# Will this change to a Trainium2 kernel pass its check?

The kernel runs 3 model parts in a row (unet, rnnt, qwen05) on the 8 cores of one Trainium2 chip. It is written with Tile and Bass and kept as a source tree under src/, which a build step joins into one file. The check builds it, runs it in the instruction-level simulator with the race detector on, and compares the outputs with a reference. The source before the change passes.

## The change

~~~diff
--- a/src/common/groupnorm.py
+++ b/src/common/groupnorm.py
@@ -4,7 +4,7 @@
 def stats(k, s, parts, t):
     for i, part in enumerate(parts):
         s.dve.up(k.nc.vector.bn_stats(out=t.stats[:, i, :], in_=part))
-def run(k, s, parts, outs, t, gain, bias, func, pair, fill, pending=None):
+def run(k, s, parts, outs, t, gain, bias, func, bank, pending=None):
     nc, v, w, dve = k.nc, k.nc.vector, t.w, s.dve
     def then(inst):
         dve.wait(dve, dve.up(inst))
@@ -14,11 +14,8 @@
         then(v.tensor_add(w[:, 0:1], w[:, 0:1], pending))
     n = dve.up(v.scalar_tensor_tensor(out=w[:, 1:2], in0=w[:, 0:1], scalar=w[:, 0:1], in1=w[:, 1:2], op0=ALU.mult, op1=ALU.add))
     s.pe.wait(dve, n)
-    ps = pair[0:80, 1, 0:2]
+    ps = k.arena.banks(bank)[0:80, 0:2]
     dve.wait(s.pe, s.pe.up(nc.tensor.matmul(ps, lhsT=k.c.groups[:], rhs=w[:, 0:2], start=True, stop=True)))
-    for _ in range(fill[1]):
-        mm = nc.tensor.matmul(pair[:, 0, 0 : fill[0].shape[1]], lhsT=k.c.ident[:], rhs=fill[0], start=True, stop=True)
-    s.pe.up(mm)
     then(v.tensor_tensor(out=w[:, 2:4], in0=ps, in1=k.c.zero_eps[:], op=ALU.add))
     n = dve.up(v.scalar_tensor_tensor(out=w[:, 6:7], in0=w[:, 2:3], scalar=w[:, 2:3], in1=w[:, 3:4], op0=ALU.mult, op1=ALU.subtract, reverse1=True))
     s.pool.wait(dve, n)
--- a/src/schedule.py
+++ b/src/schedule.py
@@ -21,7 +21,7 @@
             qwen_tables.fixed(k, q)
         elif stage == "conv2":
             send(unet_load.third(k, u) + qwen_load.vectors(k, q))
-        elif stage == "norm3":
+        elif stage == "heads":
             qwen_tables.loaded(k, q)
         elif stage == "project":
             send(rnnt_load.first(k, r) + rnnt_load.second(k, r))
--- a/src/unet/config.py
+++ b/src/unet/config.py
@@ -6,6 +6,6 @@
 HEAD = 64
 LAST = 512
 MINE = 96
-FILL = (22, 32, 16)
+FILL = (18, 26, 20)
 GAINS = ("g_r1", "b_r1", "b_c1c", "time", "g_r2", "b_r2", "b_c2c", "g_at", "b_at", "b_o")
 
--- a/src/unet/layer.py
+++ b/src/unet/layer.py
@@ -15,10 +15,10 @@
     during("conv2")
     norms.third(k, p, pairs[1])
     k.table("Exp")
-    during("norm3")
     project.run(k, p)
     during("project")
     heads.run(k, p)
+    during("heads")
     leave.run(k, p)
     leave.send(k, p)
 
--- a/src/unet/norms.py
+++ b/src/unet/norms.py
@@ -10,28 +10,33 @@
 def banks(pair):
     return [pair[0:80, b, 0 : cf.HALF] for b in range(2)]
 def fill(k, p, n):
-    return k.arena.pairs[3], (p.xs[:].rearrange("p n c -> p (n c)"), cf.FILL[n])
+    bank = k.arena.banks(6)
+    with order.section(k, pe=[p.xs, k.c.ident, k.arena.pairs[3]]) as s:
+        for _ in range(cf.FILL[n]):
+            mm = k.nc.tensor.matmul(bank[:, 0:480], lhsT=k.c.ident[:], rhs=p.xs[:].rearrange("p n c -> p (n c)"), start=True, stop=True)
+        s.pe.up(mm)
 def send(k, p, n):
     for t, out in enumerate(p.every[n % 2]):
         k.x.gather(out[:], p.h[t :: cf.KT, :], "R p t -> S (R p) t")
+    fill(k, p, n)
 def open_section(k, p, source, turned=()):
-    small = [*p.norm, k.arena.pairs[3], k.c.groups, k.c.zero_eps, k.c.ident, p.xs]
+    small = [*p.norm, k.arena.pairs[3], k.c.groups, k.c.zero_eps]
     return order.section(k, pe=[*small, *turned], dve=[*small, *source], pool=[p.w, k.c.neg_half], act=[p.w, *source])
 def first(k, p):
     pair = k.arena.pairs[0]
     ps = turn.view(pair[:, 0, :], 80, cf.T)
-    with open_section(k, p, [pair, p.pend], [p.rows]) as s:
+    with open_section(k, p, [pair, p.pend], [p.rows, k.c.ident]) as s:
         groupnorm.stats(k, s, halves(ps), p)
         s.dve.wait(s.dve, columns.to_columns(k, s, p.cols[:], p.rows[:], 7))
         s.dve.up(k.nc.vector.tensor_add(p.pend[:], p.col["b_c1c"], p.col["time"]))
-        groupnorm.run(k, s, halves(ps), halves(p.h), p, p.col["g_r1"], p.col["b_r1"], ACTF.Silu, *fill(k, p, 0))
+        groupnorm.run(k, s, halves(ps), halves(p.h), p, p.col["g_r1"], p.col["b_r1"], ACTF.Silu, 7)
     send(k, p, 0)
     with order.section(k, dve=[pair, p.x]) as s:
         s.dve.up(k.nc.vector.tensor_copy(p.x[:], ps))
 def second(k, p, pair):
     with open_section(k, p, [pair, p.pend]) as s:
         groupnorm.stats(k, s, banks(pair), p)
-        groupnorm.run(k, s, banks(pair), halves(p.h), p, p.col["g_r2"], p.col["b_r2"], ACTF.Silu, *fill(k, p, 1), pending=p.pend[:])
+        groupnorm.run(k, s, banks(pair), halves(p.h), p, p.col["g_r2"], p.col["b_r2"], ACTF.Silu, 7, pending=p.pend[:])
     send(k, p, 1)
 def third(k, p, pair):
     with open_section(k, p, [p.x, pair, p.res]) as s:
@@ -39,7 +44,7 @@
             s.dve.up(k.nc.vector.scalar_tensor_tensor(out=part, in0=conv, scalar=p.col["b_c2c"], in1=part, op0=ALU.add, op1=ALU.add))
         s.dve.own()
         groupnorm.stats(k, s, halves(p.x), p)
-        groupnorm.run(k, s, halves(p.x), halves(p.h), p, p.col["g_at"], p.col["b_at"], ACTF.Identity, *fill(k, p, 2))
+        groupnorm.run(k, s, halves(p.x), halves(p.h), p, p.col["g_at"], p.col["b_at"], ACTF.Identity, 7)
         s.act.up(k.nc.scalar.activation(
             out=p.res[:].rearrange("c r (n s) -> c n r s", s=16), in_=p.x[:].rearrange("c (n r s) -> c n r s", n=6, s=16),
             func=ACTF.Identity, bias=p.col["b_o"], scale=1.0))
~~~

## Review

The diff moves the filler matmuls out of groupnorm.run into norms.fill, which writes k.arena.banks(6), and moves qwen_tables.loaded from stage norm3 to stage heads. Which lines of src define or use arena.banks, arena.pairs, and the stage hooks?

~~~text
$ grep -rnE 'arena|during|qwen_tables|rnnt_load|qwen_load|unet_load' src
src/qwen05/down.py:5:    nc, ps = k.nc, k.arena.pairs[2 + i]
src/qwen05/layer.py:11:def run(k, p, weights, during):
src/qwen05/layer.py:18:            during(i, "columns")
src/qwen05/layer.py:31:        during(i, "first")
src/qwen05/layer.py:35:        during(i, "second")
src/qwen05/layer.py:40:        during(i, "third")
src/qwen05/tables.py:4:from src.common.arena import BF16
src/qwen05/tables.py:23:    nc, v, pairs = k.nc, k.nc.vector, k.arena.pairs
src/qwen05/tables.py:33:            ps = k.arena.banks(5 + n).bitcast(BF16)
src/qwen05/project.py:7:    nc, v, pairs, at = k.nc, k.nc.vector, k.arena.pairs, slice(h.g * cf.HALF, (h.g + 1) * cf.HALF)
src/qwen05/plan.py:1:from src.common.arena import BF16, F32
src/qwen05/plan.py:5:        put = k.arena.region(f"qwen weights {i}")
src/qwen05/plan.py:34:        put = k.arena.region("tables")
src/qwen05/plan.py:41:        put = k.arena.region("qwen work")
src/qwen05/plan.py:47:        first, slots = k.arena.region("qwen first"), k.arena.region("qwen slots")
src/qwen05/mixed.py:7:    nc, bank, turned, pair, n = k.nc, k.arena.pairs[2][:, 0, :], k.arena.pairs[2], k.arena.pairs[1], cf.ROWS
src/qwen05/columns.py:6:    nc, pairs = k.nc, (k.arena.pairs[0], k.arena.pairs[3])
src/qwen05/fold.py:5:    nc, pair = k.nc, k.arena.pairs[1]
src/qwen05/up.py:8:    pairs = [k.arena.pairs[(tiles.start + m) % 4] for m in range(len(hts))]
src/qwen05/heads.py:15:    pairs = k.arena.pairs
src/schedule.py:3:from src.qwen05 import load as qwen_load
src/schedule.py:5:from src.qwen05 import tables as qwen_tables
src/schedule.py:7:from src.rnnt import load as rnnt_load
src/schedule.py:10:from src.unet import load as unet_load
src/schedule.py:20:            send(unet_load.second(k, u))
src/schedule.py:21:            qwen_tables.fixed(k, q)
src/schedule.py:23:            send(unet_load.third(k, u) + qwen_load.vectors(k, q))
src/schedule.py:25:            qwen_tables.loaded(k, q)
src/schedule.py:27:            send(rnnt_load.first(k, r) + rnnt_load.second(k, r))
src/schedule.py:32:            send(qwen_load.attention(k, w[1], 1))
src/schedule.py:35:            send(qwen_load.mlp(k, w[1], 1)[:1])
src/schedule.py:37:            send(qwen_load.mlp(k, w[1], 1)[1:])
src/schedule.py:39:        send(unet_load.first(k, u))
src/schedule.py:42:        send(rnnt_load.third(k, r))
src/schedule.py:46:        send(qwen_load.attention(k, w[0], 0) + qwen_load.mlp(k, w[0], 0))
src/common/turn.py:1:from src.common.arena import BF16
src/common/arena.py:29:        self.slab = self.nc.alloc_sbuf_tensor("arena", [128, SIZE], mybir.dt.uint8)
src/common/arena.py:37:    def __init__(self, arena, at, end):
src/common/arena.py:38:        self.arena, self.at, self.end = arena, at, end
src/common/arena.py:45:        return self.arena.nc.alloc_sbuf_tensor_at(name, list(shape), dtype, offset=self.arena.base + at)
(85 lines in all)
~~~

The list (40 of 85 lines) shows the slab and the placing of tiles in src/common/arena.py, src/qwen05/tables.py line 33 using banks(5 + n) and src/schedule.py line 25 calling loaded. Where do the regions lie in the slab, which of them overlap, and which banks make up pairs[3]?

~~~text
$ cat -n src/common/arena.py | sed -n '1,70p'
1	from concourse import mybir
2	F32, BF16 = mybir.dt.float32, mybir.dt.bfloat16
3	BYTES = {F32: 4, BF16: 2}
4	BANK = 512
5	KB = 1024
6	SIZE = 207 * KB
7	REGIONS = {
8	    "consts": (0, 1.75),
9	    "tables": (1.75, 12.5),
10	    "unet weights": (12.5, 27.5),
11	    "rnnt rows": (12.5, 15.25),
12	    "qwen first": (15.25, 22.5),
13	    "rnnt weights": (27.5, 109),
14	    "unet gathers": (54, 62),
15	    "unet convs": (62, 67),
16	    "qwen weights 1": (27.5, 70.5),
17	    "qwen work": (70.75, 141.5),
18	    "unet work": (109, 145.5),
19	    "rnnt work": (109, 141.5),
20	    "rnnt vectors": (145.5, 151.5),
21	    "rnnt slots": (141.5, 151.75),
22	    "unet slots": (151.75, 161.75),
23	    "qwen weights 0": (162, 205),
24	    "qwen slots": (162, 190),
25	}
26	class Arena:
27	    def __init__(self, tc):
28	        self.nc = tc.nc
29	        self.slab = self.nc.alloc_sbuf_tensor("arena", [128, SIZE], mybir.dt.uint8)
30	        self.base = self.nc.sbuf_base - SIZE
31	        self.pairs = [self.nc.alloc_psum_tensor(f"banks{i}", [128, 2, BANK], F32) for i in range(4)]
32	    def banks(self, n):
33	        return self.pairs[n // 2][:, n % 2, :]
34	    def region(self, name):
35	        return Region(self, *(int(kb * KB) for kb in REGIONS[name]))
36	class Region:
37	    def __init__(self, arena, at, end):
38	        self.arena, self.at, self.end = arena, at, end
39	    def __call__(self, name, shape, dtype):
40	        size = BYTES[dtype]
41	        for n in shape[1:]:
42	            size *= n
43	        at, self.at = self.at, self.at + -(-size // 32) * 32
44	        assert at % 32 == 0 and self.at <= self.end, (name, self.at / KB, self.end / KB)
45	        return self.arena.nc.alloc_sbuf_tensor_at(name, list(shape), dtype, offset=self.arena.base + at)
~~~

Answer: pairs[3] holds banks 6 and 7; "qwen work" (70.75 to 141.5 KB) overlaps "unet work" (109 to 145.5) and "rnnt weights" (27.5 to 109). Hazard A: loaded, now at stage heads rather than norm3, could lie after the rnnt loads sent at stage project. In what order does src/schedule.py send and run these?

~~~text
$ cat -n src/schedule.py | sed -n '1,60p'
1	from src.common.kernel import Kernel
2	from src.qwen05 import layer as qwen_layer
3	from src.qwen05 import load as qwen_load
4	from src.qwen05 import plan as qwen_plan
5	from src.qwen05 import tables as qwen_tables
6	from src.rnnt import layer as rnnt_layer
7	from src.rnnt import load as rnnt_load
8	from src.rnnt import plan as rnnt_plan
9	from src.unet import layer as unet_layer
10	from src.unet import load as unet_load
11	from src.unet import plan as unet_plan
12	MOVES = 49
13	def run(tc, ins, outs):
14	    k = Kernel(tc, ins, outs)
15	    u, r, q = unet_plan.Plan(k), rnnt_plan.Plan(k), qwen_plan.Plan(k)
16	    w = [qwen_plan.Weights(k, i) for i in range(2)]
17	    send = k.stream.send
18	    def in_unet(stage):
19	        if stage == "conv1":
20	            send(unet_load.second(k, u))
21	            qwen_tables.fixed(k, q)
22	        elif stage == "conv2":
23	            send(unet_load.third(k, u) + qwen_load.vectors(k, q))
24	        elif stage == "norm3":
25	            qwen_tables.loaded(k, q)
26	        elif stage == "project":
27	            send(rnnt_load.first(k, r) + rnnt_load.second(k, r))
28	    def in_qwen(i, stage):
29	        if i == 0 and stage == "columns":
30	            rnnt_layer.send(k, r)
31	        elif i == 0 and stage == "first":
32	            send(qwen_load.attention(k, w[1], 1))
33	            k.store(1, r.slots, range(4))
34	        elif i == 0 and stage == "second":
35	            send(qwen_load.mlp(k, w[1], 1)[:1])
36	        elif i == 0 and stage == "third":
37	            send(qwen_load.mlp(k, w[1], 1)[1:])
38	    with tc.manual_schedule(), k.x.open(u.shared + r.shared + q.shared, MOVES):
39	        send(unet_load.first(k, u))
40	        k.table("Silu")
41	        unet_layer.run(k, u, in_unet)
42	        send(rnnt_load.third(k, r))
43	        k.table("Sigmoid")
44	        rnnt_layer.steps(k, r, u.y, u.yrows)
45	        k.table("Exp")
46	        send(qwen_load.attention(k, w[0], 0) + qwen_load.mlp(k, w[0], 0))
47	        k.store(0, u.slots, range(6))
48	        rnnt_layer.mlp(k, r, q.halves)
49	        qwen_layer.run(k, q, w, in_qwen)
50	        for h in q.halves:
51	            k.store(2, h.slots, h.tiles)
~~~

The diff moves qwen_tables.loaded, listed in src/qwen05/tables.py. Which tiles does loaded read and write, on which engines, and in which PSUM banks?

~~~text
$ cat -n src/qwen05/tables.py | sed -n '1,60p'
1	from concourse import mybir
2	from src.common import columns
3	from src.common import order
4	from src.common.arena import BF16
5	from src.qwen05 import config as cf
6	ALU = mybir.AluOpType
7	def fixed(k, p):
8	    g = k.nc.gpsimd
9	    with order.section(k, pool=[p.mask, p.perm, p.fold, k.c.ident, k.c.ident32, p.same]) as s:
10	        s.pool.up(g.memset(p.mask[:], 0.0))
11	        for b in range(4):
12	            s.pool.up(g.tensor_copy(p.perm[:, b * 32 : b * 32 + 32], k.c.ident[:, (b ^ 1) * 32 : (b ^ 1) * 32 + 32]))
13	        s.pool.up(g.memset(p.fold[:], 0.0))
14	        s.pool.up(g.tensor_copy(p.same[:], k.c.ident32[:, 0:16]))
15	        s.pool.own()
16	        for r in range(1, 8):
17	            s.pool.up(g.tensor_tensor(out=p.same[:], in0=p.same[:], in1=k.c.ident32[:, 16 * r : 16 * r + 16], op=ALU.add))
18	            s.pool.own()
19	        s.pool.up(g.affine_select(out=p.mask[:], in_=p.mask[:], pattern=[[-1, 128]], compare_op=ALU.is_ge, fill=cf.MASKED, base=0, channel_multiplier=1))
20	        for i in range(2):
21	            s.pool.up(g.tensor_copy(p.fold[:, i, 16 * i : 16 * i + 16], p.same[:]))
22	def loaded(k, p):
23	    nc, v, pairs = k.nc, k.nc.vector, k.arena.pairs
24	    dve = [p.cols, *p.angles, *p.angles4, p.cos, p.sin, *pairs[2:]]
25	    with order.section(k, pe=[p.rows, k.c.ident, *p.angles4, *pairs[2:]], dve=dve) as s:
26	        s.dve.wait(s.dve, columns.to_columns(k, s, p.cols[:], p.rows[:], 7))
27	        for i in (0, 2):
28	            s.dve.up(v.tensor_scalar_mul(p.cols[:, i : i + 1], p.cols[:, i : i + 1], 0.125))
29	        for n, (src, wide, out, signs) in enumerate(((p.angles[0], p.angles4[0], p.cos, (1, 1)), (p.angles[1], p.angles4[1], p.sin, (-1, 1)))):
30	            for b in range(4):
31	                count = s.dve.up(v.tensor_scalar_mul(wide[:, :, b, :], src[:], float(signs[b % 2])))
32	            s.pe.wait(s.dve, count)
33	            ps = k.arena.banks(5 + n).bitcast(BF16)
34	            for i in range(4):
35	                mm = nc.tensor.transpose(ps[:, i * 128 : i * 128 + 128], wide[:, i, :, :].rearrange("p b c -> p (b c)"), k.c.ident[:])
36	            s.dve.wait(s.pe, s.pe.up(mm))
37	            s.dve.up(v.tensor_copy(out[:], ps[:, 0:512]))
~~~

Answer: loaded reads p.rows and p.angles and writes p.cols, p.angles4, p.cos, p.sin, with PSUM banks 5 and 6 for the angles and bank number 7 passed to columns.to_columns; after the change it runs behind the send of rnnt_load.first and second (src/schedule.py line 27). Hazard A needs addresses. Which region and offset does src/qwen05/plan.py give those tiles?

~~~text
$ cat -n src/qwen05/plan.py | sed -n '1,65p'
1	from src.common.arena import BF16, F32
2	from src.qwen05 import config as cf
3	class Weights:
4	    def __init__(self, k, i):
5	        put = k.arena.region(f"qwen weights {i}")
6	        self.layer = i
7	        self.q, self.k, self.v = (put(f"q{i}_w{n}", [128, 7, 128], BF16) for n in "qkv")
8	        self.o = put(f"q{i}_wo", [128, 7, cf.C], BF16)
9	        self.gate, self.up = put(f"q{i}_wg", [128, 7, cf.HID], BF16), put(f"q{i}_wu", [128, 7, cf.HID], BF16)
10	        self.down = put(f"q{i}_wd", [128, 5, cf.C], BF16)
11	class Half:
12	    def __init__(self, put, first, slots, g):
13	        self.g, self.tiles = g, (2 * g, 2 * g + 1)
14	        name = lambda n: f"q{'ab'[g]}_{n}"
15	        self.x, self.h = put(name("x"), [cf.ROWS, cf.C], F32), put(name("h"), [cf.ROWS, cf.C], BF16)
16	        self.sq, self.norm = put(name("sq"), [cf.ROWS, cf.C], BF16), put(name("norm"), [cf.ROWS, 8], F32)
17	        self.hrows = [first(name(f"hrows{t}"), [128, cf.C], BF16) for t in range(2)]
18	        self.ht = put(name("ht"), [128, 7, cf.HALF], BF16)
19	        self.raw = [put(name(f"raw{i}"), [128, cf.HALF], BF16) for i in range(2)]
20	        self.t1 = [put(name(f"t1{i}"), [128, cf.HALF], BF16) for i in range(2)]
21	        self.t2 = [put(name(f"t2{i}"), [128, cf.HALF], BF16) for i in range(2)]
22	        self.q, self.k = put(name("q"), [128, cf.HALF], BF16), put(name("k"), [128, cf.HALF], BF16)
23	        self.v = put(name("v"), [128, 2, 128], BF16)
24	        self.soft = put(name("soft"), [128, 4, 4], F32)
25	        self.mix = [put(name(f"mix{t}"), [128, 128], BF16) for t in range(2)]
26	        self.mixes, self.mixt = put(name("mixes"), [cf.ROWS, 8, 128], BF16), put(name("mixt"), [128, 7, cf.ROWS], BF16)
27	        self.hid = put(name("hid"), [128, 5, cf.HALF], BF16)
28	        self.part = [put(name(f"part{t}"), [128, cf.C], BF16) for t in range(2)]
29	        self.parts = [put(name(f"parts{t}"), [128, cf.C], BF16) for t in range(2)]
30	        self.slots = slots(name("slots"), [cf.ROWS, 8, cf.C], BF16)
31	        self.shared = [*self.hrows, self.mixes, *self.parts, self.slots]
32	class Plan:
33	    def __init__(self, k):
34	        put = k.arena.region("tables")
35	        self.mask, self.perm = put("q_mask", [128, 128], BF16), put("q_perm", [128, 128], BF16)
36	        self.same, self.fold = put("q_same", [128, 16], F32), put("q_fold", [128, 2, cf.ROWS], BF16)
37	        self.cos, self.sin = put("q_cos", [128, cf.T], BF16), put("q_sin", [128, cf.T], BF16)
38	        self.gains = put("q_gains", [cf.ROWS, 4, cf.C], BF16)
39	        self.bv = put("q_bv", [128, 2, 128], BF16)
40	        self.rows, self.cols = put("q_rows", [4, 128], BF16), put("q_cols", [128, 4], F32)
41	        put = k.arena.region("qwen work")
42	        self.angles = [put(f"q_angle{i}", [128, 4, 32], BF16) for i in range(2)]
43	        self.angles4 = [put(f"q_angle4{i}", [128, 4, 4, 32], BF16) for i in range(2)]
44	        self.p = [put(f"q_p{i}", [128, 512], BF16) for i in range(2)]
45	        self.pt = [put(f"q_pt{i}", [128, 512], BF16) for i in range(2)]
46	        self.sg = [put(f"q_sg{i}", [128, cf.HALF], F32) for i in range(2)]
47	        first, slots = k.arena.region("qwen first"), k.arena.region("qwen slots")
48	        self.halves = [Half(put, first, slots, g) for g in range(2)]
49	        self.shared = [t for h in self.halves for t in h.shared]
~~~

The offsets of the tiles of loaded come from src/qwen05/plan.py. src/schedule.py line 27 sends rnnt_load.first and second ahead of loaded after the change. Which tiles do the region puts in src/rnnt name, and in what order and at what sizes?

~~~text
$ grep -rnE 'put\(|region\(|def (first|second|third)|load\(|return |put = |^[A-Z]+ = ' src/rnnt
src/rnnt/drive.py:5:ALU = mybir.AluOpType
src/rnnt/config.py:1:C = 640
src/rnnt/config.py:2:HALF = 320
src/rnnt/config.py:3:KT = 5
src/rnnt/config.py:4:SEQ = 16
src/rnnt/config.py:5:STEPS = 4
src/rnnt/config.py:6:ROWS = SEQ * STEPS
src/rnnt/config.py:7:GATES = 20
src/rnnt/config.py:8:GROUPS = ((0, 10), (10, 15), (15, 20))
src/rnnt/config.py:9:BANKS = ((3, 4, 5), (6, 7, 0))
src/rnnt/config.py:10:UP = 10
src/rnnt/config.py:11:EPS = 1e-5
src/rnnt/config.py:12:VECTORS = (("b_in", 20), ("b_mup", 10), ("g_m", 5), ("b_m", 5))
src/rnnt/lstm.py:5:ACTF = mybir.ActivationFunctionType
src/rnnt/lstm.py:6:def preload(k, p, i):
src/rnnt/lstm.py:10:    return mm
src/rnnt/lstm.py:16:    return mm
src/rnnt/lstm.py:22:        k.stream.open(preload(k, p, 0))
src/rnnt/lstm.py:30:                preload(k, p, i + 1)
src/rnnt/project.py:6:ALU = mybir.AluOpType
src/rnnt/plan.py:3:COUNT = sum(n for _, n in VECTORS)
src/rnnt/plan.py:6:        put = k.arena.region("rnnt weights")
src/rnnt/plan.py:7:        self.w_in, self.w_back = put("r_win", [128, 5, 2560], BF16), put("r_wback", [128, 5, 2560], BF16)
src/rnnt/plan.py:8:        self.w_o = put("r_wo", [128, 5, 640], BF16)
src/rnnt/plan.py:9:        self.w_up, self.w_down = put("r_wup", [128, 5, 1280], BF16), put("r_wdown", [128, 10, 640], BF16)
src/rnnt/plan.py:10:        put = k.arena.region("rnnt vectors")
src/rnnt/plan.py:11:        self.rows, self.cols = put("r_rows", [COUNT, 128], BF16), put("r_cols", [128, COUNT], F32)
src/rnnt/plan.py:12:        self.bias = put("r_bias", [64, 2, 640], BF16)
src/rnnt/plan.py:13:        self.hc = [put("r_h0", [16, 640], BF16), put("r_c0", [16, 640], BF16)]
src/rnnt/plan.py:14:        put = k.arena.region("rnnt rows")
src/rnnt/plan.py:15:        self.yrows, self.yout = put("r_yrows", [64, 640], BF16), put("r_yout", [64, 640], BF16)
src/rnnt/plan.py:16:        put = k.arena.region("rnnt work")
src/rnnt/plan.py:17:        self.state0, self.cell = put("r_state0", [128, 80], BF16), put("r_cell", [128, 80], F32)
src/rnnt/plan.py:18:        self.drive = put("r_drive", [128, 4, 20, 16], F32)
src/rnnt/plan.py:19:        self.sig, self.sigo = put("r_sig", [128, 160], F32), put("r_sigo", [128, 80], F32)
src/rnnt/plan.py:20:        self.cand, self.out = put("r_cand", [128, 80], F32), put("r_out", [128, 80], F32)
src/rnnt/plan.py:21:        self.fc, self.ig = put("r_fc", [128, 80], F32), put("r_ig", [128, 80], F32)
src/rnnt/plan.py:22:        self.trail = put("r_trail", [128, 5, 64], BF16)
src/rnnt/plan.py:23:        self.xb, self.x1 = put("r_xb", [64, 2, 320], F32), put("r_x1", [64, 2, 320], F32)
src/rnnt/plan.py:24:        self.stats, self.mv, self.w = put("r_stats", [64, 2, 6], F32), put("r_mv", [64, 2], F32), put("r_w", [64, 4], F32)
(50 lines in all)
~~~

Answer: q_angle at 70.75 to 71.25 KB (two of 256 bytes), q_angle4 at 71.25 to 73.25 (two of 1024), q_rows in "tables". r_win fills 27.5 to 52.5 KB and r_wback 52.5 to 77.5 (5*2560*2 bytes each), so r_wback covers angles and angles4. Does rnnt_load.first or second load r_wback, or does third?

~~~text
$ cat -n src/rnnt/load.py | sed -n '1,40p'
1	from src.common.stream import Load, whole
2	from src.rnnt.config import VECTORS
3	def matrix(w, source):
4	    rows = source[:, :].rearrange("(k p) c -> k p c", p=128)
5	    return [Load(w, w[:, t, :], rows[t]) for t in range(w.shape[1])]
6	def first(k, p):
7	    ins, loads, at = k.group("rnnt_"), [], 0
8	    for name, n in VECTORS:
9	        loads.append(Load(p.rows, p.rows[at : at + n, :], ins[name][:].rearrange("(m p) -> m p", p=128)))
10	        at += n
11	    for i, n in enumerate(("b_o", "b_mdown")):
12	        loads.append(Load(p.bias, p.bias[:, i, :], ins[n][:].partition_broadcast(64)))
13	    loads += [whole(t, ins[n][:, :]) for t, n in zip(p.hc, ("h0", "c0"))]
14	    return loads + matrix(p.w_in, ins["w_in"])
15	def second(k, p):
16	    return matrix(p.w_back, k.group("rnnt_")["w_back"])
17	def third(k, p):
18	    ins = k.group("rnnt_")
19	    return [x for w, n in ((p.w_o, "w_o"), (p.w_up, "w_mup"), (p.w_down, "w_mdown")) for x in matrix(w, ins[n])]
~~~

Answer: second loads r_wback in five slices of 5 KB; t=3 spans 67.5 to 72.5 KB and covers q_angle0 and q_angle1. That load is now sent before loaded reads the angles. How does src/common/stream.py, imported at line 1 of src/rnnt/load.py, order a sent load against readers and writers of aliased bytes?

~~~text
$ cat -n src/common/stream.py | sed -n '1,70p'
1	from typing import NamedTuple
2	RING = 12
3	class Load(NamedTuple):
4	    tensor: object
5	    out: object
6	    source: object
7	def whole(tensor, source):
8	    return Load(tensor, tensor[:], source)
9	class Stream:
10	    def __init__(self, k):
11	        self.tc, self.queue = k.tc, k.nc.sync
12	        self.ring = [k.tc.alloc_semaphore(f"load{i}") for i in range(RING)]
13	        self.gate, self.opened, self.turn = k.tc.alloc_semaphore("gate"), 0, 0
14	    def open(self, inst):
15	        inst.then_inc(self.gate, 1)
16	        self.opened += 1
17	    def send(self, loads):
18	        done, counts = {}, {}
19	        with self.tc.tile_critical(done=done):
20	            if self.opened:
21	                self.queue.wait_ge(self.gate, self.opened)
22	            for load in loads:
23	                sem = self.ring[self.turn % RING]
24	                self.turn += 1
25	                if counts.get(sem):
26	                    self.queue.wait_ge(sem, counts[sem])
27	                self.queue.dma_start(out=load.out, in_=load.source).then_inc(sem, 16)
28	                counts[sem] = counts.get(sem, 0) + 16
29	                done.setdefault((sem, counts[sem]), []).append(load.tensor[:])
~~~

src/qwen05/tables.py imports order from src/common, and line 25 opens order.section on p.rows, angles4 and pairs, without naming p.angles elsewhere than in dve. How does the section order these tiles, by name or by bytes, and does it check for overwritten contents?

~~~text
$ cat -n src/common/order.py | sed -n '1,75p'
1	from contextlib import contextmanager
2	class Line:
3	    def __init__(self, tc, engine, name):
4	        self.engine, self.sem, self.n = engine, tc.alloc_semaphore(name), 0
5	    def up(self, inst):
6	        inst.then_inc(self.sem, 1)
7	        self.n += 1
8	        return self.n
9	    def wait(self, other, n):
10	        if n > 0:
11	            self.engine.wait_ge(other.sem, n)
12	    def own(self):
13	        self.wait(self, self.n)
14	class Lines:
15	    def __init__(self, tc):
16	        nc = tc.nc
17	        self.pe, self.act, self.dve = Line(tc, nc.tensor, "pe"), Line(tc, nc.scalar, "act"), Line(tc, nc.vector, "dve")
18	        self.pool = Line(tc, nc.gpsimd, "pool")
19	        self.early = []
20	    def finished(self, line, n, *tensors):
21	        self.early.append((line, n, tensors))
22	@contextmanager
23	def section(k, **uses):
24	    done, lines = {}, k.lines
25	    lines.early = []
26	    for name in uses:
27	        getattr(lines, name).n = 0
28	    with k.tc.tile_critical(done=done):
29	        yield lines
30	        for line, n, tensors in [(getattr(lines, e), getattr(lines, e).n, t) for e, t in uses.items()] + lines.early:
31	            done.setdefault((line.sem, n), []).extend(t[:] for t in tensors)
~~~

Answer: Stream.send issues dma_start on nc.sync inside tile_critical and order.section also uses tile_critical with a done map; neither file compares bytes, so the order of aliased tensors across two sections is left to Tile. In lib/concourse, how does tile_critical order aliased tensors made by alloc_sbuf_tensor_at, and is a read of bytes now held by another tensor reported?

~~~text
$ grep -rnE 'def tile_critical|def alloc_sbuf_tensor_at|overlap|alias|[Uu]ninit|unwritten|another tensor|stale|owner' lib/concourse
(library or docs, not printed)
~~~

The hits include lib/concourse/tile_rust.pyi line 849, tile_critical, and lines 1074 and 1076, which only count aliased tensor pairs and hazards. Do pages in docs state whether Tile orders two named tensors at the same bytes, and what the simulator reports for a read of the replaced one?

~~~text
$ grep -rnE 'alloc_sbuf_tensor_at|same bytes|overlapping (tensor|bytes|address)|another tensor|tensor_alias|tile_critical.*(order|wait|done|tensor)|[Uu]ninitiali[sz]ed|unwritten' docs
(library or docs, not printed)
~~~

Answer: docs/trainium-docs/programming-models/02-tile.md line 154 says that, outside the body of a critical section and at its edges, Tile handles two tensors that alloc_sbuf_tensor_at put on shared bytes under different names as if their accesses were overlapping ones to a single tensor. loaded and the load stand in separate sections, so a missing wait is not the hazard; the contents are. Which outcome follows: does the simulator in lib/concourse report a read of bytes that a different tensor has since written?

~~~text
$ grep -rnE 'another tensor|other tensor.s|different tensor|not written|never written|last writer|last wrote|overwritten by|[Uu]ninitialized (read|memory|SBUF)|stale (read|data|bytes)|use.after.free|clobber' lib/concourse
(library or docs, not printed)
~~~

Answer: lib/concourse/bass_interp_rust.pyi line 462 describes an interpreter option, on by default, that raises when a read meets unwritten bytes or bytes of a different tensor. That settles the likely outcome of hazard A. Hazards still open are the filler's use of p.xs and the changed counts in groupnorm.run, whose surrounding lines were not read. Does the check stop at the angle read?

## Verdict

1. The change moves qwen_tables.loaded from stage norm3, before project.run, to stage heads, after heads.run. Stage project (src/schedule.py line 27) now sends rnnt_load.first and second ahead of it.
2. src/qwen05/plan.py lines 41-43 start "qwen work" at 70.75 KB: q_angle0 and q_angle1, 256 bytes each, end at 71.25 KB, and the two q_angle4 tiles end at 73.25 KB.
3. src/rnnt/plan.py lines 6-7 start at 27.5 KB: r_win takes 25 KB and r_wback lies at 52.5 to 77.5 KB. src/rnnt/load.py line 16 loads all of r_wback; its slice t=3, 67.5 to 72.5 KB, covers both angles.
4. Before, loaded consumed the angles before that load was issued. Now Tile's alias rule (02-tile.md line 154) orders loaded behind the load: no race, but the angle contents are gone.
5. src/qwen05/tables.py line 31 reads p.angles after r_wback replaced them. The simulator's default check (bass_interp_rust.pyi line 462) raises on a different tensor's bytes, likely before the damage to r_wback by angles4 shows as wrong values.
6. PSUM: the filler writes bank 6 and groupnorm.run uses bank 7, both in pairs[3] (src/common/arena.py lines 31-33); loaded lists pairs[2:]. Names are declared on both sides. The life of p.xs and the remaining counts in groupnorm.run were not read and stay open, with less weight.

Forecast: bad read.

## The check

~~~text
tile_stack_unet_rnnt_qwen05.py: 49 modules, 1258 lines
E   concourse.bass_interp.WorkerFailure: Worker process crashed during simulation: 2 (exit code 1), 3 (exit code 1), 4 (exit code 1), 5 (exit code 1), 6 (exit code 1), 7 (exit code 1), 8 (exit code 1)
E   Worker 2 raised RuntimeError: Attempt to read data for sbuf tensor timed_kernel/q_angle0_205 (id: 107) accessed memory that's potentially conflicting with
E     - timed_kernel/r_wback_165 (debug: Some(OpDebugInfo(OpDebugInfoData { op_name: None, tensorizer_id: None, filename: Some("tile_stack_unet_rnnt_qwen05.py"), lineno: Some(48), bass_funcname: Some("common_arena__Region.__call__"), kernel_name: Some("test_tile_stack_unet_rnnt_qwen05:timed_kernel"), 
E    [len(self.mem_ids) = 184]
E   caused by RuntimeError: in instruction I-1105: OpDebugInfo(OpDebugInfoData { op_name: None, tensorizer_id: None, filename: Some("tile_stack_unet_rnnt_qwen05.py"), lineno: Some(640), bass_funcname: Some("qwen05_tables__loaded"), kernel_name: Some("test_tile_stack_unet_rnnt_qwen05:timed_kernel"), 
E   (The other workers' errors are in this exception's `raised`, and on stderr.)
1 failed
~~~

## Finding the cause

The run answered bad read: q_angle0 is read in loaded while its bytes belong to r_wback, as the verdict said. The cure likely is to send rnnt_load.second only once loaded has run. How does src/unet/norms.py, the changed file, now end?

~~~text
$ cat -n src/unet/norms.py | sed -n '1,60p'
1	from concourse import mybir
2	from src.common import columns
3	from src.common import groupnorm
4	from src.common import order
5	from src.common import turn
6	from src.unet import config as cf
7	ALU, ACTF = mybir.AluOpType, mybir.ActivationFunctionType
8	def halves(t):
9	    return [t[:, 0 : cf.HALF], t[:, cf.HALF : cf.T]]
10	def banks(pair):
11	    return [pair[0:80, b, 0 : cf.HALF] for b in range(2)]
12	def fill(k, p, n):
13	    bank = k.arena.banks(6)
14	    with order.section(k, pe=[p.xs, k.c.ident, k.arena.pairs[3]]) as s:
15	        for _ in range(cf.FILL[n]):
16	            mm = k.nc.tensor.matmul(bank[:, 0:480], lhsT=k.c.ident[:], rhs=p.xs[:].rearrange("p n c -> p (n c)"), start=True, stop=True)
17	        s.pe.up(mm)
18	def send(k, p, n):
19	    for t, out in enumerate(p.every[n % 2]):
20	        k.x.gather(out[:], p.h[t :: cf.KT, :], "R p t -> S (R p) t")
21	    fill(k, p, n)
22	def open_section(k, p, source, turned=()):
23	    small = [*p.norm, k.arena.pairs[3], k.c.groups, k.c.zero_eps]
24	    return order.section(k, pe=[*small, *turned], dve=[*small, *source], pool=[p.w, k.c.neg_half], act=[p.w, *source])
25	def first(k, p):
26	    pair = k.arena.pairs[0]
27	    ps = turn.view(pair[:, 0, :], 80, cf.T)
28	    with open_section(k, p, [pair, p.pend], [p.rows, k.c.ident]) as s:
29	        groupnorm.stats(k, s, halves(ps), p)
30	        s.dve.wait(s.dve, columns.to_columns(k, s, p.cols[:], p.rows[:], 7))
31	        s.dve.up(k.nc.vector.tensor_add(p.pend[:], p.col["b_c1c"], p.col["time"]))
32	        groupnorm.run(k, s, halves(ps), halves(p.h), p, p.col["g_r1"], p.col["b_r1"], ACTF.Silu, 7)
33	    send(k, p, 0)
34	    with order.section(k, dve=[pair, p.x]) as s:
35	        s.dve.up(k.nc.vector.tensor_copy(p.x[:], ps))
36	def second(k, p, pair):
37	    with open_section(k, p, [pair, p.pend]) as s:
38	        groupnorm.stats(k, s, banks(pair), p)
39	        groupnorm.run(k, s, banks(pair), halves(p.h), p, p.col["g_r2"], p.col["b_r2"], ACTF.Silu, 7, pending=p.pend[:])
40	    send(k, p, 1)
41	def third(k, p, pair):
42	    with open_section(k, p, [p.x, pair, p.res]) as s:
43	        for part, conv in zip(halves(p.x), banks(pair)):
44	            s.dve.up(k.nc.vector.scalar_tensor_tensor(out=part, in0=conv, scalar=p.col["b_c2c"], in1=part, op0=ALU.add, op1=ALU.add))
45	        s.dve.own()
46	        groupnorm.stats(k, s, halves(p.x), p)
47	        groupnorm.run(k, s, halves(p.x), halves(p.h), p, p.col["g_at"], p.col["b_at"], ACTF.Identity, 7)
48	        s.act.up(k.nc.scalar.activation(
49	            out=p.res[:].rearrange("c r (n s) -> c n r s", s=16), in_=p.x[:].rearrange("c (n r s) -> c n r s", n=6, s=16),
50	            func=ACTF.Identity, bias=p.col["b_o"], scale=1.0))
51	    send(k, p, 2)
52	    k.x.scatter(p.resid_d[:, :], p.res[:], "R c S t -> S (R c) t")
53	    k.nc.sync.dma_start(out=p.resid[:], in_=p.resid_d[:, :].rearrange("(k p) t -> p k t", p=128))
~~~

The verdict left the counts of groupnorm.run open. With the filler's s.pe.up gone, do the PE counts that the rest of src/common/groupnorm.py waits on still match its increments?

~~~text
$ cat -n src/common/groupnorm.py | sed -n '1,45p'
1	from concourse import mybir
2	from src.common import roots
3	ALU = mybir.AluOpType
4	def stats(k, s, parts, t):
5	    for i, part in enumerate(parts):
6	        s.dve.up(k.nc.vector.bn_stats(out=t.stats[:, i, :], in_=part))
7	def run(k, s, parts, outs, t, gain, bias, func, bank, pending=None):
8	    nc, v, w, dve = k.nc, k.nc.vector, t.w, s.dve
9	    def then(inst):
10	        dve.wait(dve, dve.up(inst))
11	    dve.own()
12	    then(v.bn_aggr(out=w[:, 0:2], in_=t.stats[:, 0 : len(parts), :]))
13	    if pending is not None:
14	        then(v.tensor_add(w[:, 0:1], w[:, 0:1], pending))
15	    n = dve.up(v.scalar_tensor_tensor(out=w[:, 1:2], in0=w[:, 0:1], scalar=w[:, 0:1], in1=w[:, 1:2], op0=ALU.mult, op1=ALU.add))
16	    s.pe.wait(dve, n)
17	    ps = k.arena.banks(bank)[0:80, 0:2]
18	    dve.wait(s.pe, s.pe.up(nc.tensor.matmul(ps, lhsT=k.c.groups[:], rhs=w[:, 0:2], start=True, stop=True)))
19	    then(v.tensor_tensor(out=w[:, 2:4], in0=ps, in1=k.c.zero_eps[:], op=ALU.add))
20	    n = dve.up(v.scalar_tensor_tensor(out=w[:, 6:7], in0=w[:, 2:3], scalar=w[:, 2:3], in1=w[:, 3:4], op0=ALU.mult, op1=ALU.subtract, reverse1=True))
21	    s.pool.wait(dve, n)
22	    rstd = roots.inverse(k, s, w[:, 7:8], w[:, 6:7])
23	    if pending is not None:
24	        then(v.tensor_sub(w[:, 2:3], w[:, 2:3], pending))
25	    dve.wait(s.pool, rstd)
26	    then(v.tensor_mul(w[:, 4:5], w[:, 7:8], gain))
27	    n = dve.up(v.scalar_tensor_tensor(out=w[:, 5:6], in0=w[:, 2:3], scalar=w[:, 4:5], in1=bias, op0=ALU.mult, op1=ALU.subtract, reverse1=True))
28	    s.act.wait(dve, n)
29	    for part, out in zip(parts, outs):
30	        n = s.act.up(nc.scalar.activation(out=out, in_=part, func=func, scale=w[:, 4:5], bias=w[:, 5:6]))
31	    s.finished(s.act, n, t.h)
~~~

The verdict left the life of p.xs open. Which lines of src write or place xs, and where else are the angles, w_back, and the callers of groupnorm.run?

~~~text
$ grep -rnE '\bxs\b|angles|w_back|groupnorm\.run|during\(|sync\.' src
src/qwen05/layer.py:18:            during(i, "columns")
src/qwen05/layer.py:31:        during(i, "first")
src/qwen05/layer.py:35:        during(i, "second")
src/qwen05/layer.py:40:        during(i, "third")
src/qwen05/tables.py:24:    dve = [p.cols, *p.angles, *p.angles4, p.cos, p.sin, *pairs[2:]]
src/qwen05/tables.py:25:    with order.section(k, pe=[p.rows, k.c.ident, *p.angles4, *pairs[2:]], dve=dve) as s:
src/qwen05/tables.py:29:        for n, (src, wide, out, signs) in enumerate(((p.angles[0], p.angles4[0], p.cos, (1, 1)), (p.angles[1], p.angles4[1], p.sin, (-1, 1)))):
src/qwen05/plan.py:42:        self.angles = [put(f"q_angle{i}", [128, 4, 32], BF16) for i in range(2)]
src/qwen05/plan.py:43:        self.angles4 = [put(f"q_angle4{i}", [128, 4, 4, 32], BF16) for i in range(2)]
src/qwen05/load.py:29:    return loads + [whole(t, ins[n][:, :].rearrange("(i p) c -> p i c", p=128)) for t, n in zip(p.angles, ("cos", "sin"))]
src/common/kernel.py:13:        self.stream, self.pid = stream.Stream(self), self.nc.sync.partition_id()
src/common/kernel.py:22:            self.nc.sync.dma_start(out=rows[n], in_=slots[i * 16 : i * 16 + 16, :, :])
src/rnnt/down.py:5:    nc, pair, xs = k.nc, k.arena.pairs[0], [h.x for h in halves]
src/rnnt/down.py:6:    with order.section(k, pe=[p.w_down, p.hid, pair], dve=[pair, p.xb, p.yrows, *xs], act=[*xs, p.yrows]) as s:
src/rnnt/down.py:14:        for x, at in zip(xs, (0, 32)):
src/rnnt/lstm.py:15:        mm = matmul.accumulate(k, out, ((p.w_back[:, t, m * 128 : m * 128 + 128], state(t)) for t in range(cf.KT)), start=False, stop=m == m1 - 1)
src/rnnt/lstm.py:21:    with order.section(k, pe=[p.w_back, p.drive, p.state0, p.trail, k.c.ident32, *pairs], act=act, dve=dve) as s:
src/rnnt/plan.py:7:        self.w_in, self.w_back = put("r_win", [128, 5, 2560], BF16), put("r_wback", [128, 5, 2560], BF16)
src/rnnt/load.py:16:    return matrix(p.w_back, k.group("rnnt_")["w_back"])
src/unet/layer.py:12:    during("conv1")
src/unet/layer.py:15:    during("conv2")
src/unet/layer.py:19:    during("project")
src/unet/layer.py:21:    during("heads")
src/unet/plan.py:13:        self.xs = put("u_xs", [128, 6, 80], BF16)
src/unet/enter.py:5:    with order.section(k, pe=[p.xs, k.c.ident, pair]) as s:
src/unet/enter.py:6:        s.pe.up(turn.blocks(k, pair[:, 0, :], [p.xs[:, n, :] for n in range(6)], 128))
src/unet/load.py:7:    loads = [whole(p.xs, ins["x"][:, :].rearrange("(n p) c -> p n c", n=6))]
src/unet/norms.py:14:    with order.section(k, pe=[p.xs, k.c.ident, k.arena.pairs[3]]) as s:
src/unet/norms.py:16:            mm = k.nc.tensor.matmul(bank[:, 0:480], lhsT=k.c.ident[:], rhs=p.xs[:].rearrange("p n c -> p (n c)"), start=True, stop=True)
src/unet/norms.py:32:        groupnorm.run(k, s, halves(ps), halves(p.h), p, p.col["g_r1"], p.col["b_r1"], ACTF.Silu, 7)
src/unet/norms.py:39:        groupnorm.run(k, s, banks(pair), halves(p.h), p, p.col["g_r2"], p.col["b_r2"], ACTF.Silu, 7, pending=p.pend[:])
src/unet/norms.py:47:        groupnorm.run(k, s, halves(p.x), halves(p.h), p, p.col["g_at"], p.col["b_at"], ACTF.Identity, 7)
src/unet/norms.py:53:    k.nc.sync.dma_start(out=p.resid[:], in_=p.resid_d[:, :].rearrange("(k p) t -> p k t", p=128))
~~~

Answer: groupnorm.run waits at line 18 on the count its own matmul returns, so its PE counts match; xs is placed at src/unet/plan.py line 13 and the filler reads it until the third send. Which region holds u_xs, and does another unet tile share its bytes?

~~~text
$ cat -n src/unet/plan.py | sed -n '1,50p'
1	from src.common.arena import BF16, F32
2	from src.unet import config as cf
3	class Plan:
4	    def __init__(self, k):
5	        put = k.arena.region("unet weights")
6	        self.wqk, self.wk2, self.wq2 = (put(f"u_w{n}", [128, 5, 128], BF16) for n in ("qk", "k2", "q2"))
7	        self.wv, self.bv = put("u_wv", [128, 5, 192], BF16), put("u_bv", [128, 192], BF16)
8	        self.wo = put("u_wo", [128, 5, 640], BF16)
9	        self.y, self.yrows = put("u_y", [128, 5, 96], BF16), put("u_yrows", [96, 640], BF16)
10	        put = k.arena.region("unet convs")
11	        self.w1, self.w2 = put("u_w1", [128, 3, 5, 80], BF16), put("u_w2", [128, 3, 5, 80], BF16)
12	        put = k.arena.region("unet work")
13	        self.xs = put("u_xs", [128, 6, 80], BF16)
14	        self.rows = put("u_rows", [len(cf.GAINS), 80], BF16)
15	        self.qrows = put("u_qrows", [3, 128], BF16)
16	        self.cols, self.qcols = put("u_cols", [80, 10], F32), put("u_qcols", [128, 3], F32)
17	        self.bq8, self.pend = put("u_bq8", [128, 2], F32), put("u_pend", [80, 1], F32)
18	        self.stats, self.w = put("u_stats", [80, 2, 6], F32), put("u_w", [80, 8], F32)
19	        self.x = put("u_x", [80, 768], F32)
20	        self.h = put("u_h", [80, 768], BF16)
21	        gathers = (put, k.arena.region("unet gathers"))
22	        self.every = [[place(f"u_every{n}{t}", [128, 768], BF16) for t in range(5)] for n, place in enumerate(gathers)]
23	        self.res = put("u_res", [80, 8, 96], F32)
24	        self.mine = put("u_mine", [128, 5, 96], BF16)
25	        self.q, self.k = put("u_q", [64, 768], BF16), put("u_k", [64, 768], BF16)
26	        self.q2, self.k2, self.v = put("u_q2", [128, 96], BF16), put("u_k2", [128, 768], BF16), put("u_v", [128, 6, 192], BF16)
27	        self.p = [put(f"u_p{i}", [128, 768], BF16) for i in range(2)]
28	        self.pt = [put(f"u_pt{i}", [128, 768], BF16) for i in range(2)]
29	        self.soft = put("u_soft", [128, 8, 4], F32)
30	        self.mix, self.mix2 = [put(f"u_mix{t}", [128, 64], BF16) for t in range(6)], put("u_mix2", [96, 128], BF16)
31	        self.mixes, self.mixt = put("u_mixes", [96, 8, 64], BF16), put("u_mixt", [128, 5, 96], BF16)
32	        self.resid = put("u_resid", [128, 5, 96], F32)
33	        self.slots = k.arena.region("unet slots")("u_slots", [96, 8, 640], BF16)
34	        self.resid_d = k.nc.dram_tensor("u_resid_d", [640, 96], F32)
35	        self.col = {n: self.cols[:, i : i + 1] for i, n in enumerate(cf.GAINS)}
36	        self.norm = [self.stats, self.w, self.cols]
37	        self.shared = [*self.every[0], *self.every[1], self.resid_d, self.mixes, self.slots]
~~~

The grep showed the project hook at src/unet/layer.py line 19 and the heads hook at line 21. What runs between and after these hooks?

~~~text
$ cat -n src/unet/layer.py | sed -n '1,30p'
1	from src.unet import conv
2	from src.unet import enter
3	from src.unet import heads
4	from src.unet import leave
5	from src.unet import norms
6	from src.unet import project
7	def run(k, p, during):
8	    pairs = k.arena.pairs
9	    enter.run(k, p)
10	    norms.first(k, p)
11	    conv.run(k, p.w1, p.every[0], pairs[0])
12	    during("conv1")
13	    norms.second(k, p, pairs[0])
14	    conv.run(k, p.w2, p.every[1], pairs[1])
15	    during("conv2")
16	    norms.third(k, p, pairs[1])
17	    k.table("Exp")
18	    project.run(k, p)
19	    during("project")
20	    heads.run(k, p)
21	    during("heads")
22	    leave.run(k, p)
23	    leave.send(k, p)
~~~

The patch would send r_wback at stage heads, so its neighbours matter. In src/unet, which lines of heads, leave and project open sections, use PSUM pairs or move data, and do they name tiles that loaded or r_wback touch?

~~~text
$ grep -rnE 'section\(|pairs|gather|scatter|dma_start|region\(' src/unet
src/unet/layer.py:8:    pairs = k.arena.pairs
src/unet/layer.py:11:    conv.run(k, p.w1, p.every[0], pairs[0])
src/unet/layer.py:13:    norms.second(k, p, pairs[0])
src/unet/layer.py:14:    conv.run(k, p.w2, p.every[1], pairs[1])
src/unet/layer.py:16:    norms.third(k, p, pairs[1])
src/unet/project.py:14:    nc, v, pairs, every = k.nc, k.nc.vector, k.arena.pairs, p.every[0]
src/unet/project.py:15:    pe = [p.qrows, k.c.ident, p.wqk, p.wk2, p.wq2, p.wv, p.mine, *every, *pairs]
src/unet/project.py:16:    act = [pairs[0], pairs[1], pairs[3], p.q, p.q2, p.k2, p.bq8, p.qcols]
src/unet/project.py:17:    with order.section(k, pe=pe, act=act, dve=[pairs[0], *pairs[2:], p.k, p.v, p.qcols, p.bq8, p.bv], pool=[p.mine, *every]) as s:
src/unet/project.py:24:            for w, pair in ((p.wqk, pairs[0]), (p.wk2, pairs[1])):
src/unet/project.py:27:                    if pair is pairs[0] and t == b == 0:
src/unet/project.py:33:        s.act.up(nc.scalar.activation(out=p.q[:].rearrange(TWO, b=2), in_=pairs[0][0:64, :, 0 : cf.HALF], func=ACTF.Identity, scale=0.125, bias=p.bq8[0:64, 0:1]))
src/unet/project.py:35:        s.dve.up(v.tensor_scalar(out=p.k[:].rearrange(TWO, b=2), in0=pairs[0][64:128, :, 0 : cf.HALF], scalar1=p.qcols[64:128, 0:1], scalar2=None, op0=ALU.add))
src/unet/project.py:37:        s.act.up(nc.scalar.activation(out=p.k2[:].rearrange(TWO, b=2), in_=pairs[1][:, :, 0 : cf.HALF], func=ACTF.Identity, scale=1.0, bias=p.qcols[:, 1:2]))
src/unet/plan.py:5:        put = k.arena.region("unet weights")
src/unet/plan.py:10:        put = k.arena.region("unet convs")
src/unet/plan.py:12:        put = k.arena.region("unet work")
src/unet/plan.py:21:        gathers = (put, k.arena.region("unet gathers"))
src/unet/plan.py:22:        self.every = [[place(f"u_every{n}{t}", [128, 768], BF16) for t in range(5)] for n, place in enumerate(gathers)]
src/unet/plan.py:33:        self.slots = k.arena.region("unet slots")("u_slots", [96, 8, 640], BF16)
src/unet/leave.py:6:    nc, banks, pairs = k.nc, k.arena.banks, k.arena.pairs
src/unet/leave.py:7:    pe, n = [p.mixes, p.mix2, p.mixt, p.wo, p.y, k.c.ident, *pairs[:2]], cf.MINE
src/unet/leave.py:8:    with order.section(k, pe=pe, dve=[p.mixt, p.resid, p.y, p.yrows, *pairs[:2]]) as s:
src/unet/leave.py:9:        pairs_of_heads = [p.mixes[:, 2 * r : 2 * r + 2, :].rearrange("t r d -> t (r d)") for r in range(4)]
src/unet/leave.py:10:        s.dve.wait(s.pe, s.pe.up(turn.blocks(k, banks(0), [*pairs_of_heads, p.mix2[:]], n)))
src/unet/leave.py:22:    k.x.gather(p.slots[:], p.yrows[:], "R t c -> S t R c", hold=True)
src/unet/conv.py:4:    with order.section(k, pe=[w, *h, pair]) as s:
src/unet/enter.py:4:    pair = k.arena.pairs[0]
src/unet/enter.py:5:    with order.section(k, pe=[p.xs, k.c.ident, pair]) as s:
src/unet/heads.py:12:    pairs = k.arena.pairs
src/unet/heads.py:13:    pe = [p.q, p.k, p.q2, p.k2, p.v, k.c.ident, *p.p, *p.pt, *pairs]
src/unet/heads.py:14:    with order.section(k, pe=pe, act=[*pairs[:3], p.soft, *p.p, *p.pt], dve=[*pairs, p.soft, *p.pt, p.mix2]) as s:
src/unet/norms.py:14:    with order.section(k, pe=[p.xs, k.c.ident, k.arena.pairs[3]]) as s:
src/unet/norms.py:20:        k.x.gather(out[:], p.h[t :: cf.KT, :], "R p t -> S (R p) t")
src/unet/norms.py:22:def open_section(k, p, source, turned=()):
src/unet/norms.py:23:    small = [*p.norm, k.arena.pairs[3], k.c.groups, k.c.zero_eps]
src/unet/norms.py:24:    return order.section(k, pe=[*small, *turned], dve=[*small, *source], pool=[p.w, k.c.neg_half], act=[p.w, *source])
src/unet/norms.py:26:    pair = k.arena.pairs[0]
src/unet/norms.py:28:    with open_section(k, p, [pair, p.pend], [p.rows, k.c.ident]) as s:
src/unet/norms.py:34:    with order.section(k, dve=[pair, p.x]) as s:
(44 lines in all)
~~~

Answer: u_xs opens the region "unet work" at 109 KB, beside the other unet tiles, and heads.run stands between the two hooks and leave.run after both; the printed lines show no use of r_wback in unet. Does sending r_wback after loaded, with rnnt_load.first still sent at stage project, cure the read of q_angle0?

The message names a read of q_angle0 in loaded whose bytes r_wback has taken. src/qwen05/plan.py line 42 puts q_angle0 at 70.75 KB, and src/rnnt/plan.py line 7 puts r_wback at 52.5 to 77.5 KB. The angles are loaded by src/qwen05/load.py line 29 at stage conv2. At stage project, src/schedule.py line 27 sends rnnt_load.second, which writes r_wback. The change moved loaded from norm3 (before project.run) to heads (src/unet/layer.py line 21), so the load precedes the reads of src/qwen05/tables.py line 31 in program order. At the edges of these two sections Tile keeps that order for the aliases, and r_wback is the last writer when DVE reads the angles. The cure leaves loaded at heads and sends r_wback behind it; r_win and the vectors stay at project.

~~~diff
--- a/src/schedule.py
+++ b/src/schedule.py
@@ -23,8 +23,9 @@
             send(unet_load.third(k, u) + qwen_load.vectors(k, q))
         elif stage == "heads":
             qwen_tables.loaded(k, q)
+            send(rnnt_load.second(k, r))
         elif stage == "project":
-            send(rnnt_load.first(k, r) + rnnt_load.second(k, r))
+            send(rnnt_load.first(k, r))
     def in_qwen(i, stage):
         if i == 0 and stage == "columns":
             rnnt_layer.send(k, r)
~~~

The check likely passes: the angles are read and angles4 used before r_wback overwrites them, and the order first, second, third on the sync queue is kept. A remaining risk is a fault later in the run that this error hid.

~~~text
tile_stack_unet_rnnt_qwen05.py: 49 modules, 1259 lines
Relative error of output 0 in the simulator: 2.677e-03
Relative error of output 1 in the simulator: 3.647e-03
Relative error of output 2 in the simulator: 4.148e-03
1 passed
~~~

The fix was run again with one part left out at a time (lines of the changed kernel):
- src/schedule.py:26: needed; without it: E   concourse.bass_interp.WorkerFailure: Worker process crashed during simulation: 1 (exit code 1), 2 (exit code 1), 3 (exit code 1), 4 (exit code 1), 5 (exit code 1), 6 (exit code 1), 7 (exit code 1)
- src/schedule.py:27: needed; without it: E   concourse.bass_interp.WorkerFailure: Worker process crashed during simulation: 1 (exit code 1), 2 (exit code 1), 4 (exit code 1), 5 (exit code 1), 7 (exit code 1), 8 (exit code 1)

## Why

In src/schedule.py the change moved qwen_tables.loaded from stage norm3 to stage heads, behind the send of rnnt_load.second at stage project. That send fills r_wback, which takes 52.5 to 77.5 KB of the arena and so covers q_angle0 at 70.75 KB. The failing run named this pair: loaded read q_angle0 and met bytes of r_wback. With loaded left at heads and only the send of r_wback moved behind it, the run passed, so the place of that send decides the failure. The runs do not isolate what q_angle1 or the q_angle4 tiles, which also lie under r_wback, would have done on their own.

In these runs the kernel failed with the load of r_wback sent before loaded read the angles, and held with that load sent once, after loaded.

Read before the verdict: src/common/arena.py:1-70, src/schedule.py:1-60, src/qwen05/tables.py:1-60, src/qwen05/plan.py:1-65, src/rnnt/load.py:1-40, src/common/stream.py:1-70, src/common/order.py:1-75.
